# Will this change to a Trainium2 kernel pass its check?

The kernel runs 3 model parts in a row (swinl, fnetl, tinyllama) on the 8 cores of one Trainium2 chip. It is written with Tile and Bass and kept as a source tree under src/, which a build step joins into one file. The check builds it, runs it in the instruction-level simulator with the race detector on, and compares the outputs with a reference. The source before the change passes.

## The change

~~~diff
--- a/src/common/arena.py
+++ b/src/common/arena.py
@@ -3,11 +3,12 @@
     "const": 7680,
     "w_in": 24576,
     "w_o": 9216,
-    "w_mlp1": 73728,
+    "w_mlp1": 9216,
     "w_dft": 32768,
     "w_mlp2": 16384,
+    "w_l3": 69632,
     "x1": 25600,
-    "x2": 22880,
+    "x2": 17760,
 }
 class Arena:
     def __init__(self, nc):
--- a/src/fnetl/first_norm.py
+++ b/src/fnetl/first_norm.py
@@ -9,6 +9,6 @@
     k.at["x1b"] = done
     k.give([done], 4)
     k.at["x1f"] = k.dve.mark(nc.vector.scalar_tensor_tensor(out=t["x1f"][:], in0=t["t1"][:], scalar=t["mv3"][:, 3:4], in1=t["b_a0"][:], op0=OP.mult, op1=OP.add))
-def send(k, a, blocks):
-    rows.send(k, f"x1g{a}", k.t["x1g"], k.t["x1b"], a, blocks, k.at["x1b"])
+def send(k, a, blocks, *after):
+    rows.send(k, f"x1g{a}", k.t["x1g"], k.t["x1b"], a, blocks, k.at["x1b"], *after)
 
--- a/src/fnetl/fourier.py
+++ b/src/fnetl/fourier.py
@@ -3,29 +3,30 @@
     nc, t = k.nc, k.t
     k.take(bank)
     k.pe.wait(k.at[f"xg{n}"], k.at["tT"])
-    out = k.arena.bank(bank)[:, :256].rearrange("p (m c) -> p m c", c=128)
-    for m in range(2):
-        f = 2 * n + m
+    out = k.arena.bank(bank)[:, :384].rearrange("p (m c) -> p m c", c=128)
+    for m in range(3):
+        f = 3 * n + m
         for a in range(3):
             inst = nc.tensor.matmul(out[:, m, :], lhsT=t["xg"][:, a, 128 * f : 128 * f + 128], rhs=t["tT"][:, a].rearrange("p j c -> p (j c)"), start=a == 0, stop=a == 2)
     lane.wait(k.pe.mark(inst))
-    k.at[f"pq{n}"] = copy(k, lane, t["pq"][:, 2 * n : 2 * n + 2].rearrange("p m j c -> p m (j c)"), out)
+    k.at[f"pq{n}"] = copy(k, lane, t["pq"][:, 3 * n : 3 * n + 3].rearrange("p m j c -> p m (j c)"), out)
     k.give([k.at[f"pq{n}"]], bank)
 def residual(k):
     nc, t = k.nc, k.t
     k.take(4)
-    k.pe.wait(k.at["y0_2"])
+    k.pe.wait(k.at["y0c1"])
     y = k.arena.bank(4)
     own, y0 = t["ident"][:, 80:128], t["y0"]
     nc.tensor.matmul(y[0:48, :], lhsT=own, rhs=y0[:, 0:512], start=True, stop=False, skip_group_check=True)
     nc.tensor.matmul(y[64:112, 0:256], lhsT=own, rhs=y0[:, 512:768], start=True, stop=False, skip_group_check=True)
-    nc.tensor.matmul(y[64:112, 256:512], lhsT=own, rhs=y0[:, 0:256], start=False, stop=False, skip_group_check=True)
+    inst = nc.tensor.matmul(y[64:112, 256:512], lhsT=own, rhs=y0[:, 0:256], start=False, stop=False, skip_group_check=True)
+    k.at["y0_read"] = k.pe.mark(inst)
 def channels(k):
     nc, t = k.nc, k.t
     y = k.arena.bank(4)
     for j, name in enumerate(("cos_d", "sin_d")):
         for kt in range(8):
-            k.pe.wait(k.at[f"{name}{kt // 4}"], k.at[f"pq{kt % 6 // 2}"])
+            k.pe.wait(k.at[f"{name}{kt // 4}"], k.at[f"pq{kt % 6 // 3}"])
             for h in range(2):
                 inst = nc.tensor.matmul(
                     y[64 * h : 64 * h + 64, :],
--- a/src/fnetl/mlp.py
+++ b/src/fnetl/mlp.py
@@ -32,7 +32,12 @@
         lane.wait(last[n])
         done.append(copy(k, lane, t["part2"][:, a, 512 * n : 512 * n + 512], k.arena.bank(b0 + n)))
         k.give([done[n]], b0 + n)
-    k.exchange.send(f"red2_{a}", t["red2"][:, a, :], t["part2"][:, a, :], *done, rearrange="R (S b) f -> S (R b) f")
+    k.at[f"part2_{a}"] = done
+    if a == 2:
+        send(k, a)
+def send(k, a, *after):
+    t = k.t
+    k.exchange.send(f"red2_{a}", t["red2"][:, a, :], t["part2"][:, a, :], k.at[f"part2_{a}"], *after, rearrange="R (S b) f -> S (R b) f")
 def second_norm(k, blocks, out, banks):
     nc, t = k.nc, k.t
     b, b_stats = banks
--- a/src/fnetl/plan.py
+++ b/src/fnetl/plan.py
@@ -6,10 +6,11 @@
     ("w_dn2", "w_mlp2", 8192, [128, 4, 1024], BF16),
     ("rows2", "w_mlp2", 0, [1, 4, 1024], BF16),
     ("t_rows", "w_mlp2", 8192, [48, 2, 384], BF16),
-    ("g_a0", "x2", 18432, [128, 512], BF16),
-    ("b_a0", "x2", 19456, [128, 512], BF16),
-    ("g_b0", "x2", 20480, [128, 512], BF16),
-    ("b_b0", "x2", 21504, [128, 512], BF16),
+    ("g_a0", "x2", 12288, [128, 512], BF16),
+    ("b_a0", "x2", 13312, [128, 512], BF16),
+    ("g_b0", "x2", 14336, [128, 512], BF16),
+    ("b_b0", "x2", 15360, [128, 512], BF16),
+    ("y1r", "x2", 16384, [128, 512], BF16),
     ("b_up2b", "const", 5280, [128, 4], BF16),
     ("b_up2", "const", 5312, [128, 4], F32),
     ("st3", "const", 5344, [128, 6], F32),
@@ -17,15 +18,14 @@
     ("tT", "w_o", 0, [128, 3, 2, 64], BF16),
     ("pq", "w_o", 768, [128, 6, 2, 64], BF16),
     ("b_dn2", "w_o", 2304, [1, 1024], BF16),
-    ("xT", "w_in", 0, [128, 8, 3, 128], BF16),
-    ("hid2", "w_in", 6144, [128, 4, 3, 128], BF16),
-    ("part2", "w_in", 9216, [128, 3, 1024], BF16),
-    ("x1f", "w_in", 15360, [128, 512], F32),
-    ("t1", "w_in", 17408, [128, 512], F32),
-    ("x1b", "w_in", 19456, [128, 512], BF16),
-    ("y1c", "w_in", 21248, [128, 512], BF16),
-    ("y1r", "w_in", 22272, [128, 512], BF16),
-    ("x1g", "x2", 0, [128, 3, 1024], BF16),
+    ("x1f", "w_o", 4352, [128, 512], F32),
+    ("x1b", "w_o", 6400, [128, 512], BF16),
+    ("y1c", "w_o", 7424, [128, 512], BF16),
+    ("t1", "w_in", 19200, [128, 512], F32),
+    ("x1g", "w_l3", 45056, [128, 3, 1024], BF16),
+    ("xT", "w_dft", 0, [128, 8, 3, 128], BF16),
+    ("hid2", "w_dft", 6144, [128, 4, 3, 128], BF16),
+    ("part2", "w_dft", 9216, [128, 3, 1024], BF16),
     ("red2", "x1", 7680, [128, 3, 1024], BF16),
     ("y1g", "x1", 13824, [128, 3, 1024], BF16),
 ]
--- a/src/schedule.py
+++ b/src/schedule.py
@@ -51,12 +51,12 @@
     k.stream.until("w_o")
     fnetl_loads.small(k)
     tiny_loads.small(k)
-    k.stream.until("w_up1_3")
+    k.stream.until("cos_d1")
     consts.windows(k)
     fnetl_loads.tables(k)
+    k.at["y0_zero"] = k.pool.mark(nc.gpsimd.memset(t["y0"][:], 0.0))
     attention.run(k)
     nc.scalar.preload_act_table(ACT.Gelu_apprx_tanh)
-    k.stream.until("sin_d1", k.at["mix2"])
     oproj.begin(k)
     mix.transpose(k, 0, 7)
     oproj.add(k, 0)
@@ -65,58 +65,78 @@
     tables.spread(k, (2, 3, 5, 6))
     mix.transpose(k, 2, 7)
     oproj.add(k, 2)
+    k.stream.until("sin_d0", k.at["mix_got2"])
     ln_in.more_columns(k)
-    k.pe.wait(k.at["w_up1_0"])
-    hot = t["w_up1"][:, 0, :512]
+    k.pe.wait(k.at["w_up1"])
+    hot = t["w_up1"][:].rearrange("p k c -> p (k c)")[:, :512]
     warm(k, 6, 7, hot)
     ln_mid.normalize(k)
     ln_mid.transposed(k)
+    ln_mid.send(k, "c")
     consts.pairs(k)
+    fnetl_loads.bias_row(k, k.at["x1_1"])
+    ln_mid.send(k, "d", k.at["h2cg"])
     tables.transpose(k)
-    mlp.up(k, (4, 5, 6, 0))
-    fnetl_loads.bias_row(k, k.at["x1_1"])
-    mlp.down(k, (1, 2, 3))
-    k.stream.until("w_gate0", k.at["y0_2"])
+    warm(k, 12, 7, hot)
+    mlp.up(k, "c", (4, 5, 6))
+    k.stream.until("sin_d1", k.at["h2cg"])
+    mlp.down(k, "c", (0, 2, 4), (k.dve, k.act))
+    for i in range(3):
+        mlp.send(k, "c", i)
+    mlp.up(k, "d", (6, 7))
+    k.dve.wait(k.at["y0_zero"])
+    mlp.finish(k, "c", 0, ((64, 128),))
     fourier.residual(k)
+    mlp.down(k, "d", (6, 2), (k.act, k.act))
+    warm(k, 4, 5, hot)
     fourier.positions(k, 0, 5, k.dve)
     fourier.positions(k, 1, 6, k.act)
-    warm(k, 6, 7, t["w_dn1"][:, 0, :])
-    fourier.positions(k, 2, 5, k.dve)
+    k.stream.until("w_gate0", k.at["xg1"])
+    ln_mid.send(k, "e", k.at["xg1"])
+    for i in range(2):
+        mlp.send(k, "d", i)
     fourier.channels(k)
     first_norm.run(k)
+    mlp.up(k, "e", (6, 7, 0))
+    mlp.down(k, "e", (6, 0, 2), (k.act, k.act))
     first_norm.send(k, 2, 1)
     k.stream.until("w_gate1", k.at["x1b"])
-    warm(k, 8, 7, t["cos_d"][:, 0, :])
     rows.transpose(k, 2, "x1g2", (2, 3))
+    first_norm.send(k, 0, 2, k.at["x1g2_1"])
     mlp2.up(k, 2, 3, (0, 1, 6, 5))
-    first_norm.send(k, 0, 2)
     mlp2.down(k, 2, 2, 4, (k.dve, k.act))
-    k.stream.until("w_up32", k.at["hid2_2_3"])
     for a in range(2):
         rows.transpose(k, a, "x1g0", (2, 3))
+    k.stream.until("w_up32", k.at["hid2_2_3"])
     mlp2.up(k, 0, 2, (6, 7))
+    for i in range(3):
+        mlp.send(k, "e", i, k.at["red2_2"])
     done = mlp2.second_norm(k, (2,), t["y1c"][:], (0, 1))
     k.at["y1c_own"] = done
     rows.send(k, "y1c", t["y1g"], t["y1c"], 2, 1, done)
-    k.stream.until("w_dn3_3", done)
+    k.stream.until("w_dn3_3", done, k.at["xT1_1"])
     mlp2.down(k, 0, 0, 6, (k.act, k.act))
     mlp2.down(k, 1, 0, 6, (k.act, k.act))
+    for a in range(2):
+        mlp2.send(k, a, k.at["y1c_1"])
     inputs.gain(k)
     inputs.transposed(k)
     inputs.scale(k)
     gate_up.matmuls(k, 0)
     gate_up.silu(k, 0)
+    mlp.finish(k, "d", 6, ((0, 32),), k.at["y0_read"])
+    mlp.finish(k, "e", 6, ((32, 64), (64, 80)), k.at["y0_read"])
+    mlp.send_rest(k, k.at["y0d1"], k.at["y0e1"])
     done = mlp2.second_norm(k, (0, 1), t["y1r"][:], (6, 7))
     rows.send(k, "y1r", t["y1g"], t["y1r"], 0, 2, done)
     gate_up.matmuls(k, 1)
     gate_up.silu(k, 1)
-    mlp.send_rest(k, k.at["hid3_1"])
     gate_up.transpose(k, 0)
     down.first_half(k)
     gate_up.transpose(k, 1)
     down.second_half(k)
+    seen(k, "outs0", *(k.at[n] for n in ("y0ng", "xg0", "xg1")))
     seen(k, "outs1", *(k.at[n] for n in ("y1c_0", "y1c_1", "y1r_0", "y1r_1")))
-    seen(k, "outs0", *(k.at[n] for n in ("y0ng", "xg0", "xg1", "xg2")))
     down.finish(k)
     seen(k, "outs2", *(k.at[f"y2g_{n}"] for n in range(4)))
 
--- a/src/shards.py
+++ b/src/shards.py
@@ -11,6 +11,9 @@
         "swinl_w_v": (None, HALF),
         "swinl_b_v": (HALF,),
         "swinl_pos_bias": (HALF, None),
+        "swinl_w_up": (None, ALL),
+        "swinl_b_up": (ALL,),
+        "swinl_w_down": (ALL, None),
         "fnetl_w_m0up": (None, ALL),
         "fnetl_b_m0up": (ALL,),
         "fnetl_w_m0down": (ALL, None),
--- a/src/swinl/config.py
+++ b/src/swinl/config.py
@@ -1,9 +1,8 @@
 D, HEADS, HD = 768, 12, 32
 SCALE = 0.176776695
 EPS = 1e-5
-HIDDEN_TILES = 24
-OUT_CHUNKS = 3
-CHUNK = D // OUT_CHUNKS
+HIDDEN_TILES = 3
+BATCHES = {"c": (5, 8), "d": (0, 2), "e": (2, 5)}
 VW = 33
 COLS = {"g_a": 0, "b_a": 6, "g_m": 12, "b_m": 18, "b_up": 24}
 ROWS = {"b_q": 48, "b_k": 51}
--- a/src/swinl/ln_in.py
+++ b/src/swinl/ln_in.py
@@ -14,7 +14,7 @@
     k.give([k.at["cols_in"]], 2)
 def more_columns(k):
     k.dve.wait(k.at["colb"])
-    k.at["cols"] = k.dve.mark(k.nc.vector.tensor_copy(k.t["cols"][:, 12:48], k.t["colb"][:, 12:48]))
+    k.at["cols"] = k.dve.mark(k.nc.vector.tensor_copy(k.t["cols"][:, 12:27], k.t["colb"][:, 12:27]))
 def col(k, name, i):
     c = COL[name] + i
     return k.t["cols"][:, c : c + 1]
--- a/src/swinl/ln_mid.py
+++ b/src/swinl/ln_mid.py
@@ -1,6 +1,6 @@
 from src.common import norm
 from src.common.types import ACT, BF16, OP
-from src.swinl.config import EPS
+from src.swinl.config import BATCHES, EPS
 from src.swinl.ln_in import col
 def normalize(k):
     nc, t = k.nc, k.t
@@ -31,10 +31,15 @@
             inst = nc.tensor.transpose(pt[:, j, :], xn[:, kt, :], t["ident"][:])
         (k.dve, k.act)[half].wait(k.pe.mark(inst), k.at["cols"])
         banks.append(pt)
-    for j in range(3):
-        a = k.dve.mark(nc.vector.tensor_scalar(out=t["h2T"][:, j, :], in0=banks[0][:, j, :], scalar1=col(k, "g_m", j), scalar2=col(k, "b_m", j), op0=OP.mult, op1=OP.add))
-        b = k.act.mark(nc.scalar.activation(t["h2T"][:, 3 + j, :], banks[1][:, j, :], ACT.Identity, bias=col(k, "b_m", 3 + j), scale=col(k, "g_m", 3 + j)))
-        k.at[f"h2T{j}"], k.at[f"h2T{3 + j}"] = a, b
+    for batch, (lo, hi) in BATCHES.items():
+        for j in range(3):
+            src, dst = [b[:, j, 16 * lo : 16 * hi] for b in banks], t["h2" + batch]
+            a = k.dve.mark(nc.vector.tensor_scalar(out=dst[:, j, :], in0=src[0], scalar1=col(k, "g_m", j), scalar2=col(k, "b_m", j), op0=OP.mult, op1=OP.add))
+            b = k.act.mark(nc.scalar.activation(dst[:, 3 + j, :], src[1], ACT.Identity, bias=col(k, "b_m", 3 + j), scale=col(k, "g_m", 3 + j)))
+        k.at["h2" + batch] = [a, b]
     k.give([a], 2)
     k.give([b], 3)
+def send(k, batch, *after):
+    src, dst = k.t["h2" + batch][:].rearrange("p k c -> p (k c)"), k.t[f"h2{batch}g"][:].rearrange("p r k c -> p r (k c)")
+    k.exchange.send(f"h2{batch}g", dst, src, k.at["h2" + batch], *after, repeat="R p c -> S p R c")
 
--- a/src/swinl/loads.py
+++ b/src/swinl/loads.py
@@ -13,9 +13,7 @@
         src = bass.AP(pb.tensor, pb.offset + 2047 * i + 768, [[1, 32], [4 * 2047, 3], [1, 480]])
         out.append((f"vtab{i}", t["vtab"][32 * i : 32 * i + 32, :, :], src))
     out += [("w_v", t["w_v"][:], runs(ins["swinl_w_v"])), ("w_o", t["w_o"][:], tiled(ins["swinl_w_o"]))]
-    up, down = runs(ins["swinl_w_up"]), runs(ins["swinl_w_down"])
-    out += [(f"w_up1_{i}", t["w_up1"][:, i : i + 1, :], up[:, i : i + 1, :]) for i in range(6)]
-    return out + [(f"w_dn1_{i}", t["w_dn1"][:, 6 * i : 6 * i + 6, :], down[:, 6 * i : 6 * i + 6, :]) for i in range(4)]
+    return out + [("w_up1", t["w_up1"][:], runs(ins["swinl_w_up"])), ("w_dn1", t["w_dn1"][:], runs(ins["swinl_w_down"]))]
 def small(k):
     t, ins = k.t, k.ins
     rows = [(t["rows"][3 * i : 3 * i + 3, :], ins["swinl_" + n].rearrange("(k p) -> k p", p=128)) for i, n in enumerate(ROWS)]
--- a/src/swinl/mlp.py
+++ b/src/swinl/mlp.py
@@ -1,36 +1,60 @@
+from src.common.lanes import copy
 from src.common.types import ACT, OP
-from src.swinl.config import CHUNK, HIDDEN_TILES, OUT_CHUNKS
+from src.swinl.config import BATCHES, HIDDEN_TILES
 from src.swinl.ln_in import col
-from src.swinl.qkv import ORDER
-def up(k, banks):
+def up(k, batch, banks):
     nc, t = k.nc, k.t
+    lo, hi = BATCHES[batch]
+    blocks = hi - lo
     w = t["w_up1"][:].rearrange("p k (c m) -> p k m c", m=HIDDEN_TILES)
+    k.pe.wait(k.at[f"h2{batch}g"], k.at["w_up1"])
     for m in range(HIDDEN_TILES):
         b = banks[m % len(banks)]
         k.take(b)
-        out = k.arena.bank(b)[:, :128]
-        for i, kt in enumerate(ORDER):
-            k.pe.wait(k.at[f"h2T{kt}"], k.at[f"w_up1_{kt}"])
-            inst = nc.tensor.matmul(out, lhsT=w[:, kt, m, :], rhs=t["h2T"][:, kt, :], start=i == 0, stop=i == 5)
+        out = k.arena.bank(b)[:, : 128 * blocks]
+        for kt in range(6):
+            inst = nc.tensor.matmul(out, lhsT=w[:, kt, m, :], rhs=t[f"h2{batch}g"][:, :, kt, :], start=kt == 0, stop=kt == 5)
         k.act.wait(k.pe.mark(inst))
-        k.at[f"hid1_{m}"] = k.act.mark(nc.scalar.activation(t["hid1"][:, m, :], out, ACT.Gelu_apprx_tanh, bias=col(k, "b_up", m)))
-        k.give([k.at[f"hid1_{m}"]], b)
-def down(k, banks):
+        dst = t["hid" + batch][:, m].rearrange("p a (r b) -> p r a b", b=16)
+        src = out.rearrange("p (r a b) -> p r a b", a=blocks, b=16)
+        k.at[f"hid{batch}{m}"] = k.act.mark(nc.scalar.activation(dst, src, ACT.Gelu_apprx_tanh, bias=col(k, "b_up", m)))
+        k.give([k.at[f"hid{batch}{m}"]], b)
+def down(k, batch, banks, lanes):
     nc, t = k.nc, k.t
-    for n in range(OUT_CHUNKS):
-        b, c = banks[n], slice(CHUNK * n, CHUNK * n + CHUNK)
-        k.take(b)
-        out = k.arena.bank(b)[:, :CHUNK]
+    k.pe.wait(k.at["w_dn1"], *(k.at[f"hid{batch}{m}"] for m in range(HIDDEN_TILES)))
+    lo, hi = BATCHES[batch]
+    for i in range(hi - lo):
+        done, b0 = [], banks[i % len(banks)]
+        k.take(b0, b0 + 1)
+        for n, lane in enumerate(lanes):
+            out = k.arena.bank(b0 + n)[:, :384]
+            for m in range(HIDDEN_TILES):
+                inst = nc.tensor.matmul(out, lhsT=t["hid" + batch][:, m, i, :], rhs=t["w_dn1"][:, m, 384 * n : 384 * n + 384], start=m == 0, stop=m == 2)
+            lane.wait(k.pe.mark(inst))
+            done.append(copy(k, lane, t["part" + batch][:, i, 384 * n : 384 * n + 384], out))
+            k.give([done[n]], b0 + n)
+        k.at[f"part{batch}{i}"] = done
+def send(k, batch, i, *after):
+    dst, src = (k.t[name + batch][:, i, :] for name in ("red", "part"))
+    k.exchange.send(f"red{batch}{i}", dst, src, k.at[f"part{batch}{i}"], *after, rearrange="R (S b) f -> S (R b) f")
+def finish(k, batch, b0, rows, *after):
+    nc, t = k.nc, k.t
+    lo, hi = BATCHES[batch]
+    k.take(b0, b0 + 1)
+    for n in range(2):
+        c, out = slice(384 * n, 384 * n + 384), k.arena.bank(b0 + n)[:, :384]
         nc.tensor.matmul(out, lhsT=t["ones"][:], rhs=t["b_dn1"][:, c], start=True, stop=False)
-        for m in range(HIDDEN_TILES):
-            k.pe.wait(k.at[f"hid1_{m}"], k.at[f"w_dn1_{m // 6}"])
-            inst = nc.tensor.matmul(out, lhsT=t["hid1"][:, m, :], rhs=t["w_dn1"][:, m, c], start=False, stop=m == HIDDEN_TILES - 1)
-        k.at["down1"] = k.pe.mark(inst)
-        k.dve.wait(k.at["down1"], k.at["x1s1"])
-        done = k.dve.mark(nc.vector.tensor_tensor(out=t["y0"][:, c], in0=out, in1=t["x1"][:, c], op=OP.add))
-        k.give([done], b)
-        k.at[f"y0_{n}"] = done
-        k.exchange.send(f"xg{n}", t["xg"][:, :, c], t["y0"][80:128, c], done, repeat="R (a b) f -> S (R b) a f", sizes={"a": 3})
+        for g in range(lo, hi):
+            k.pe.wait(k.at[f"red{batch}{g - lo}"])
+            at = 128 - 16 * g
+            inst = nc.tensor.matmul(out, lhsT=t["wsel"][:, at : at + 128], rhs=t["red" + batch][:, g - lo, c], start=False, stop=g == hi - 1)
+        k.dve.wait(k.pe.mark(inst), k.at["x1s1"], *after)
+        for r0, r1 in rows:
+            done = k.dve.mark(nc.vector.tensor_tensor(out=t["y0"][r0:r1, c], in0=out[r0:r1, :], in1=t["x1"][r0:r1, c], op=OP.add))
+        k.give([done], b0 + n)
+        k.at[f"y0{batch}{n}"] = done
+        if batch == "c":
+            k.exchange.send(f"xg{n}", t["xg"][:, :, c], t["y0"][80:128, c], done, repeat="R (a b) f -> S (R b) a f", sizes={"a": 3})
 def send_rest(k, *after):
     k.exchange.send("y0ng", k.t["y0ng"][:], k.t["y0"][:80, :], *after, repeat="R (g b) f -> S (R b) g f", sizes={"g": 5})
 
--- a/src/swinl/plan.py
+++ b/src/swinl/plan.py
@@ -5,8 +5,8 @@
     ("w_v", "w_in", 9216, [128, 6, 384], BF16),
     ("vtab", "w_in", 13824, [128, 3, 480], BF16),
     ("w_o", "w_o", 0, [128, 6, 768], BF16),
-    ("w_up1", "w_mlp1", 0, [128, 6, 3072], BF16),
-    ("w_dn1", "w_mlp1", 36864, [128, 24, 768], BF16),
+    ("w_up1", "w_mlp1", 0, [128, 6, 384], BF16),
+    ("w_dn1", "w_mlp1", 4608, [128, 3, 768], BF16),
     ("colb", "const", 1152, [128, 48], BF16),
     ("rows", "const", 1248, [6, 128], BF16),
     ("cols", "const", 1504, [128, 60], F32),
@@ -33,10 +33,23 @@
     ("b_v", "x1", 24128, [1, 384], BF16),
     ("x1", "x2", 0, [128, 768], F32),
     ("xn2", "x2", 3072, [128, 768], BF16),
-    ("h2T", "x2", 4608, [128, 6, 128], BF16),
-    ("hid1", "x2", 6144, [128, 24, 128], BF16),
-    ("y0", "x2", 12288, [128, 768], BF16),
-    ("xg", "x2", 13824, [128, 3, 768], BF16),
+    ("y0", "x2", 4608, [128, 768], BF16),
+    ("h2c", "x2", 6144, [128, 6, 48], BF16),
+    ("h2d", "x2", 6720, [128, 6, 32], BF16),
+    ("h2e", "x2", 7104, [128, 6, 48], BF16),
+    ("h2cg", "w_l3", 45056, [128, 8, 6, 48], BF16),
+    ("hidc", "w_l3", 49664, [128, 3, 3, 128], BF16),
+    ("partc", "w_l3", 51968, [128, 3, 768], BF16),
+    ("redc", "w_l3", 56576, [128, 3, 768], BF16),
+    ("h2dg", "w_l3", 61184, [128, 8, 6, 32], BF16),
+    ("hidd", "w_l3", 64256, [128, 3, 2, 128], BF16),
+    ("partd", "w_l3", 65792, [128, 2, 768], BF16),
+    ("h2eg", "w_in", 0, [128, 8, 6, 48], BF16),
+    ("hide", "w_in", 4608, [128, 3, 3, 128], BF16),
+    ("parte", "w_in", 6912, [128, 3, 768], BF16),
+    ("rede", "w_in", 11520, [128, 3, 768], BF16),
+    ("redd", "w_in", 16128, [128, 2, 768], BF16),
+    ("xg", "x2", 7680, [128, 3, 768], BF16),
     ("y0ng", "x1", 0, [128, 5, 768], BF16),
 ]
 
--- a/src/tinyllama/plan.py
+++ b/src/tinyllama/plan.py
@@ -1,20 +1,20 @@
 from src.common.types import BF16, F32
 PLAN = [
-    ("w_gate", "w_mlp1", 0, [128, 16, 704], BF16),
-    ("w_up3", "w_mlp1", 22528, [128, 16, 704], BF16),
-    ("w_dn3", "w_mlp1", 45056, [128, 6, 2048], BF16),
+    ("w_gate", "w_l3", 0, [128, 16, 704], BF16),
+    ("w_up3", "w_l3", 22528, [128, 16, 704], BF16),
+    ("w_dn3", "w_l3", 45056, [128, 6, 2048], BF16),
     ("g_colb", "const", 7168, [128, 16], BF16),
     ("g_col", "const", 7424, [128, 16], F32),
     ("ms", "const", 7488, [128, 8], F32),
-    ("hT3", "w_dft", 0, [128, 16, 128], BF16),
-    ("th", "w_dft", 4096, [128, 704], F32),
-    ("gated", "w_dft", 6912, [128, 704], F32),
-    ("hid3", "w_dft", 9728, [128, 704], BF16),
-    ("hidT3", "w_dft", 11136, [128, 6, 128], BF16),
-    ("part3", "w_dft", 12672, [128, 2048], BF16),
-    ("red3", "w_dft", 16768, [128, 2048], BF16),
-    ("y2", "w_dft", 20864, [128, 512], BF16),
-    ("square", "w_dft", 21888, [128, 1024], BF16),
+    ("hT3", "w_dft", 15360, [128, 16, 128], BF16),
+    ("th", "w_dft", 19456, [128, 704], F32),
+    ("gated", "w_dft", 22272, [128, 704], F32),
+    ("hid3", "w_dft", 25088, [128, 704], BF16),
+    ("hidT3", "w_dft", 26496, [128, 6, 128], BF16),
+    ("part3", "w_dft", 28032, [128, 2048], BF16),
+    ("red3", "w_in", 0, [128, 2048], BF16),
+    ("y2", "w_in", 21248, [128, 512], BF16),
+    ("square", "w_in", 22272, [128, 1024], BF16),
     ("y2g", "x1", 19968, [128, 2048], BF16),
 ]
 
~~~

## Review

The change moves the swinl MLP from full weights on each core to sharded weights with exchanges, and it resizes the arena regions w_mlp1 and x2, adds w_l3, and lays out other tiles in w_in and w_dft. Which files does src/ hold, so that the allocator, the exchange code and the stream of loads can be found?

~~~text
$ wc -l src/*
    1 src/NAME
  206 src/build.py
   36 src/common/arena.py
   46 src/common/consts.py
   12 src/common/exchange.py
   36 src/common/kernel.py
   22 src/common/lanes.py
   19 src/common/norm.py
   41 src/common/stream.py
    3 src/common/types.py
    4 src/common/warm.py
    5 src/fnetl/config.py
   13 src/fnetl/first_norm.py
   38 src/fnetl/fourier.py
   25 src/fnetl/loads.py
   53 src/fnetl/mlp.py
   25 src/fnetl/norm.py
   31 src/fnetl/plan.py
   19 src/fnetl/rows.py
   26 src/fnetl/tables.py
    6 src/main.py
  121 src/schedule.py
   20 src/shards.py
  121 src/swinl/attention.py
   10 src/swinl/config.py
   48 src/swinl/ln_in.py
   39 src/swinl/ln_mid.py
   26 src/swinl/loads.py
   26 src/swinl/mix.py
   35 src/swinl/mlp.py
   23 src/swinl/oproj.py
   41 src/swinl/plan.py
   43 src/swinl/qkv.py
    4 src/tinyllama/config.py
   41 src/tinyllama/down.py
   42 src/tinyllama/gate_up.py
   40 src/tinyllama/inputs.py
   16 src/tinyllama/loads.py
   19 src/tinyllama/plan.py
 1382 total
~~~

The listing shows src/common/exchange.py with 12 lines, and the change adds many calls of its send. Which queue and semaphores does each exchange use, and what does it wait for before it writes?

~~~text
$ cat -n src/common/exchange.py | sed -n '1,12p'
1	class Exchange:
2	    def __init__(self, k):
3	        self.k, self.n = k, 0
4	    def send(self, name, dst, src, *after, **form):
5	        k, tc = self.k, self.k.tc
6	        got, sent = tc.alloc_semaphore(f"got_{self.n}", fresh=True), tc.alloc_semaphore(f"sent_{self.n}")
7	        self.n += 1
8	        k.pool.wait(*after)
9	        i = k.nc.gpsimd.remote_dma_broadcast_einops(dst, src, remote_sem=got, local_sem=sent, **form)
10	        k.at[name] = got, i.ins.remote_sem_inc()
11	        k.sent.append((sent, k.nc.gpsimd.remote_dma_broadcast_local_sem_inc))
12	        return k.sent[-1]
~~~

The listing shows src/common/kernel.py with 36 lines, where the kernel object k is likely defined. What do take, give, at, and the engine lanes do there?

~~~text
$ cat -n src/common/kernel.py | sed -n '1,36p'
1	from src.common.arena import Arena
2	from src.common.exchange import Exchange
3	from src.common.lanes import Lane
4	from src.common.stream import Side, Stream
5	class Kernel:
6	    def __init__(self, tc, ins):
7	        self.tc, self.nc, self.ins = tc, tc.nc, ins
8	        nc = tc.nc
9	        self.pe, self.act, self.dve = Lane(tc, nc.tensor, "pe"), Lane(tc, nc.scalar, "act"), Lane(tc, nc.vector, "dve")
10	        self.pool, self.sp = Lane(tc, nc.gpsimd, "pool"), Lane(tc, nc.sync, "sp")
11	        self.arena = Arena(nc)
12	        self.t, self.at, self.sent = {}, {}, []
13	        self.bank_free = {b: () for b in range(8)}
14	        self.stream, self.exchange = Stream(self), Exchange(self)
15	        self.act_side, self.pool_side, self.sp_side = Side(self, self.act, "aside"), Side(self, self.pool, "pside"), Side(self, self.sp, "sside")
16	    def put(self, plan):
17	        for name, zone, offset, shape, dtype in plan:
18	            self.t[name] = self.arena.put(name, zone, offset, shape, dtype)
19	    def take(self, *banks):
20	        for b in banks:
21	            self.pe.wait(*self.bank_free[b])
22	    def give(self, marks, *banks):
23	        for b in banks:
24	            self.bank_free[b] = tuple(marks)
25	    def close(self, done, early):
26	        for sem, n in self.sent:
27	            self.pool.wait((sem, n))
28	        self.pool.mark(self.nc.gpsimd.memset(self.t["tiny"][:, 2:3], 0.0))
29	        for name in early:
30	            for other in self.arena.aliases(name):
31	                early = {**early, other: early[name]}
32	        rest = [t[:] for n, t in self.t.items() if n not in early]
33	        for lane in (self.pe, self.act, self.dve, self.pool):
34	            done[lane.sem, lane.n] = list(rest)
35	        for name, (sem, n) in early.items():
36	            done.setdefault((sem, n), []).append(self.t[name][:])
~~~

The listing shows src/common/stream.py with 41 lines, and the change moves several stream.until lines. On which queue do the loads run, in what order, and what does until wait for before a load writes?

~~~text
$ cat -n src/common/stream.py | sed -n '1,41p'
1	RING = 8
2	PIECE = 4096
3	class Stream:
4	    def __init__(self, k):
5	        self.k, self.n, self.queue = k, 0, []
6	        self.ring = [k.tc.alloc_semaphore(f"load_{i}") for i in range(RING)]
7	    def add(self, loads):
8	        for name, dst, src in loads:
9	            rows = dst.shape[1] if len(dst.shape) == 3 else 1
10	            step = rows
11	            while step > 1 and 2 * step * dst.shape[-1] > PIECE:
12	                step = -(-step // 2)
13	            for lo in range(0, rows, step):
14	                hi = min(lo + step, rows)
15	                part = (dst, src) if rows == 1 else (dst[:, lo:hi, :], src[:, lo:hi, :])
16	                self.queue.append((name if hi == rows else None, *part))
17	    def until(self, last, *after):
18	        k = self.k
19	        k.sp.wait(*after)
20	        while True:
21	            name, dst, src = self.queue.pop(0)
22	            i, turn = self.n % RING, self.n // RING
23	            self.n += 1
24	            if turn:
25	                k.sp.wait((self.ring[i], 16 * turn))
26	            k.nc.sync.dma_start(out=dst, in_=src).then_inc(self.ring[i], 16)
27	            self.pieces = getattr(self, "pieces", []) + [(self.ring[i], 16 * (turn + 1))]
28	            if name:
29	                k.at[name], self.pieces = self.pieces, []
30	            if name == last:
31	                return
32	class Side:
33	    def __init__(self, k, lane, name):
34	        self.k, self.lane, self.name, self.n = k, lane, name, 0
35	    def load(self, parts, *after):
36	        sem = self.k.tc.alloc_semaphore(f"{self.name}_{self.n}")
37	        self.n += 1
38	        self.lane.wait(*after)
39	        for dst, src in parts:
40	            self.lane.e.dma_start(out=dst, in_=src).then_inc(sem, 16)
41	        return sem, 16 * len(parts)
~~~

Lines 1, 6 and 22 to 27 of stream.py show a ring of eight load semaphores for loads on the sync queue, and exchange.py shows that a send waits on the pool engine. Hazards to settle: new overlaps in w_in, w_dft and w_l3; y0_zero against y0; lost waits before remote writes; pool order. Which tiles and live bytes does src/swinl/plan.py hold?

~~~text
$ cat -n src/swinl/plan.py | sed -n '1,41p'
1	from src.common.types import BF16, F32
2	PLAN = [
3	    ("w_q", "w_in", 0, [128, 6, 384], BF16),
4	    ("w_k", "w_in", 4608, [128, 6, 384], BF16),
5	    ("w_v", "w_in", 9216, [128, 6, 384], BF16),
6	    ("vtab", "w_in", 13824, [128, 3, 480], BF16),
7	    ("w_o", "w_o", 0, [128, 6, 768], BF16),
8	    ("w_up1", "w_mlp1", 0, [128, 6, 3072], BF16),
9	    ("w_dn1", "w_mlp1", 36864, [128, 24, 768], BF16),
10	    ("colb", "const", 1152, [128, 48], BF16),
11	    ("rows", "const", 1248, [6, 128], BF16),
12	    ("cols", "const", 1504, [128, 60], F32),
13	    ("b_o", "const", 1760, [1, 768], BF16),
14	    ("b_dn1", "const", 3296, [1, 768], BF16),
15	    ("st1", "const", 4832, [128, 2, 12], F32),
16	    ("mv1", "const", 4928, [128, 2, 4], F32),
17	    ("mx", "const", 4960, [128, 6, 4], F32),
18	    ("rs", "const", 5056, [128, 3, 8], F32),
19	    ("st2", "const", 5152, [128, 12], F32),
20	    ("mv2", "const", 5216, [128, 4], F32),
21	    ("xw", "w_in", 16704, [128, 2, 768], BF16),
22	    ("p", "w_in", 19776, [128, 2, 4, 256], BF16),
23	    ("xn", "x1", 0, [128, 2, 768], BF16),
24	    ("hT", "x1", 3072, [128, 6, 256], BF16),
25	    ("qT", "x1", 6144, [128, 3, 256], BF16),
26	    ("kT", "x1", 7680, [128, 3, 256], BF16),
27	    ("v", "x1", 9216, [128, 2, 12, 33], BF16),
28	    ("pT", "x1", 10816, [128, 2, 8, 128], BF16),
29	    ("mix", "x1", 14912, [128, 3, 2, 128], BF16),
30	    ("mix_got", "x1", 17984, [128, 3, 2, 128], BF16),
31	    ("mixT", "x1", 19520, [128, 2, 3, 4, 32], BF16),
32	    ("x_got", "x1", 21056, [128, 2, 768], BF16),
33	    ("b_v", "x1", 24128, [1, 384], BF16),
34	    ("x1", "x2", 0, [128, 768], F32),
35	    ("xn2", "x2", 3072, [128, 768], BF16),
36	    ("h2T", "x2", 4608, [128, 6, 128], BF16),
37	    ("hid1", "x2", 6144, [128, 24, 128], BF16),
38	    ("y0", "x2", 12288, [128, 768], BF16),
39	    ("xg", "x2", 13824, [128, 3, 768], BF16),
40	    ("y0ng", "x1", 0, [128, 5, 768], BF16),
41	]
~~~

The swinl plan puts w_q, w_k, w_v, vtab, xw and p in w_in up to byte 23872, where the change now puts h2eg, hide, parte, rede and redd. What does src/fnetl/plan.py place in x1, x2 and w_dft beside the moved tiles?

~~~text
$ cat -n src/fnetl/plan.py | sed -n '1,31p'
1	from src.common.types import BF16, F32
2	PLAN = [
3	    ("cos_d", "w_dft", 0, [128, 8, 1024], BF16),
4	    ("sin_d", "w_dft", 16384, [128, 8, 1024], BF16),
5	    ("w_up2", "w_mlp2", 0, [128, 8, 512], BF16),
6	    ("w_dn2", "w_mlp2", 8192, [128, 4, 1024], BF16),
7	    ("rows2", "w_mlp2", 0, [1, 4, 1024], BF16),
8	    ("t_rows", "w_mlp2", 8192, [48, 2, 384], BF16),
9	    ("g_a0", "x2", 18432, [128, 512], BF16),
10	    ("b_a0", "x2", 19456, [128, 512], BF16),
11	    ("g_b0", "x2", 20480, [128, 512], BF16),
12	    ("b_b0", "x2", 21504, [128, 512], BF16),
13	    ("b_up2b", "const", 5280, [128, 4], BF16),
14	    ("b_up2", "const", 5312, [128, 4], F32),
15	    ("st3", "const", 5344, [128, 6], F32),
16	    ("mv3", "const", 5376, [128, 8], F32),
17	    ("tT", "w_o", 0, [128, 3, 2, 64], BF16),
18	    ("pq", "w_o", 768, [128, 6, 2, 64], BF16),
19	    ("b_dn2", "w_o", 2304, [1, 1024], BF16),
20	    ("xT", "w_in", 0, [128, 8, 3, 128], BF16),
21	    ("hid2", "w_in", 6144, [128, 4, 3, 128], BF16),
22	    ("part2", "w_in", 9216, [128, 3, 1024], BF16),
23	    ("x1f", "w_in", 15360, [128, 512], F32),
24	    ("t1", "w_in", 17408, [128, 512], F32),
25	    ("x1b", "w_in", 19456, [128, 512], BF16),
26	    ("y1c", "w_in", 21248, [128, 512], BF16),
27	    ("y1r", "w_in", 22272, [128, 512], BF16),
28	    ("x1g", "x2", 0, [128, 3, 1024], BF16),
29	    ("red2", "x1", 7680, [128, 3, 1024], BF16),
30	    ("y1g", "x1", 13824, [128, 3, 1024], BF16),
31	]
~~~

xT, hid2 and part2 now lie over cos_d. What names and waits do rows.send and rows.transpose in src/fnetl/rows.py set, so that x1g2_1, x1g0_1, xT1_1 and y1c_1 can be placed?

~~~text
$ cat -n src/fnetl/rows.py | sed -n '1,19p'
1	from src.common.lanes import copy
2	from src.common.types import BF16
3	def send(k, name, dst, src, a, blocks, *after):
4	    for h in range(2):
5	        lo, n = 64 * h + 16 * a, 16 * blocks
6	        out = dst[:, a : a + blocks, 512 * h : 512 * h + 512]
7	        k.exchange.send(f"{name}_{h}", out, src[lo : lo + n, :], *after, repeat="R (a b) f -> S (R b) a f", sizes={"a": blocks})
8	def transpose(k, a, name, banks):
9	    nc, t = k.nc, k.t
10	    for h, lane in enumerate((k.dve, k.act)):
11	        k.take(banks[h])
12	        k.pe.wait(k.at[f"{name}_{h}"])
13	        pt = k.arena.bank(banks[h], dtype=BF16)[:, :512].rearrange("p (c r) -> p c r", r=128)
14	        x = t["x1g"][:, a, 512 * h : 512 * h + 512].rearrange("p (q c) -> p c q", c=4)
15	        for c in range(4):
16	            inst = nc.tensor.transpose(pt[:, c, :], x[:, c, :], t["ident"][:])
17	        lane.wait(k.pe.mark(inst))
18	        k.at[f"xT{a}_{h}"] = copy(k, lane, t["xT"][:, 4 * h : 4 * h + 4, a, :], pt)
19	        k.give([k.at[f"xT{a}_{h}"]], banks[h])
~~~

rows.py lines 9 to 19 put xT1_1 after both halves of the transposes on the tensor engine, so w_dn3 waits for the reads of x1g there. What do up, down and second_norm in src/fnetl/mlp.py wait for, and which banks do they take and give?

~~~text
$ cat -n src/fnetl/mlp.py | sed -n '1,53p'
1	from src.common.lanes import copy
2	from src.common.types import ACT, OP
3	from src.fnetl import norm
4	from src.fnetl.config import HIDDEN_TILES
5	def up(k, lo, hi, banks):
6	    nc, t = k.nc, k.t
7	    w_up = t["w_up2"][:].rearrange("p k (c m) -> p k m c", m=4)
8	    k.pe.wait(k.at["w_up2_0"], k.at["w_up2_1"], *(k.at[f"xT{a}_{h}"] for a in range(lo, hi) for h in range(2)))
9	    for m in range(HIDDEN_TILES):
10	        b = banks[m % len(banks)]
11	        k.take(b)
12	        out = k.arena.bank(b)[:, : 128 * (hi - lo)]
13	        for kt in range(8):
14	            inst = nc.tensor.matmul(out, lhsT=w_up[:, kt, m, :], rhs=t["xT"][:, kt, lo:hi, :].rearrange("p a r -> p (a r)"), start=kt == 0, stop=kt == 7)
15	        k.act.wait(k.pe.mark(inst), k.at["tT"])
16	        dst = t["hid2"][:, m, lo:hi, :].rearrange("p a r -> p (a r)")
17	        k.at[f"hid2_{lo}_{m}"] = k.act.mark(nc.scalar.activation(dst, out, ACT.Gelu_apprx_tanh, bias=t["b_up2"][:, m : m + 1]))
18	        k.give([k.at[f"hid2_{lo}_{m}"]], b)
19	def down(k, a, lo, b0, lanes):
20	    nc, t = k.nc, k.t
21	    k.take(b0, b0 + 1)
22	    k.pe.wait(k.at["w_dn2"])
23	    last = []
24	    for m in range(HIDDEN_TILES):
25	        k.pe.wait(k.at[f"hid2_{lo}_{m}"])
26	        for n in range(2):
27	            inst = nc.tensor.matmul(k.arena.bank(b0 + n), lhsT=t["hid2"][:, m, a, :], rhs=t["w_dn2"][:, m, 512 * n : 512 * n + 512], start=m == 0, stop=m == 3)
28	            if m == 3:
29	                last.append(k.pe.mark(inst))
30	    done = []
31	    for n, lane in enumerate(lanes):
32	        lane.wait(last[n])
33	        done.append(copy(k, lane, t["part2"][:, a, 512 * n : 512 * n + 512], k.arena.bank(b0 + n)))
34	        k.give([done[n]], b0 + n)
35	    k.exchange.send(f"red2_{a}", t["red2"][:, a, :], t["part2"][:, a, :], *done, rearrange="R (S b) f -> S (R b) f")
36	def second_norm(k, blocks, out, banks):
37	    nc, t = k.nc, k.t
38	    b, b_stats = banks
39	    k.take(b)
40	    v = k.arena.bank(b)
41	    k.pe.wait(k.at["b_dn2"])
42	    for h in range(2):
43	        nc.tensor.matmul(v[64 * h : 64 * h + 64, :], lhsT=t["ones"][:, :64], rhs=t["b_dn2"][:, 512 * h : 512 * h + 512], start=True, stop=False, skip_group_check=True)
44	    for a in blocks:
45	        k.pe.wait(k.at[f"red2_{a}"])
46	        for h in range(2):
47	            at = 128 - 16 * a
48	            inst = nc.tensor.matmul(v[64 * h : 64 * h + 64, :], lhsT=t["wsel"][:, at : at + 64], rhs=t["red2"][:, a, 512 * h : 512 * h + 512], start=False, stop=a == blocks[-1], skip_group_check=True)
49	    k.dve.wait(k.pe.mark(inst), k.at["x1f"])
50	    m = k.dve.then(nc.vector.tensor_tensor(out=t["t1"][:], in0=v, in1=t["x1f"][:], op=OP.add))
51	    k.give([m], b)
52	    rstd = norm.stats(k, t["t1"][:], b_stats, m)
53	    return norm.apply(k, out, t["t1"][:], "g_b0", "b_b0", rstd)
~~~

Does second_norm's y1c, through red2_2, tell that partd was already read by its own send? Which lines of docs/ state what an arrival or a later send proves about the source of an earlier broadcast?

~~~text
$ grep -rnE '(broadcast_einops|local_sem|remote send|sends?).*(order|prove|read|overwrit|reuse|sourc)' docs
(library or docs, not printed)
~~~

docs/trainium-docs/engines/05-dma-engines.md line 510 is about reading data that another core sent; it does not say what a later send proves about the source of an earlier one. Does src/tinyllama/loads.py let w_dn3_2 or w_dn3_3 cover the bytes 65792 to 68864 of w_l3 where partd lies?

~~~text
$ cat -n src/tinyllama/loads.py | sed -n '1,16p'
1	from src.swinl.loads import tiled
2	def stream_down(k):
3	    t, src, out = k.t, k.ins["tinyllama_w_down"], []
4	    for i, (lo, hi) in enumerate(((0, 2), (2, 4), (4, 5))):
5	        out.append((f"w_dn3_{i}", t["w_dn3"][:, lo:hi, :], tiled(src[128 * lo : 128 * hi, :])))
6	    return out + [("w_dn3_3", t["w_dn3"][:64, 5, :], src[640:, :])]
7	def stream_gate_up(k):
8	    t, ins, out = k.t, k.ins, []
9	    for i in range(4):
10	        for name, src in (("w_gate", "tinyllama_w_gate"), ("w_up3", "tinyllama_w_up")):
11	            rows = ins[src][:, :].rearrange("(h p k) n -> h p k n", h=2, p=128)[i // 2, :, 4 * (i % 2) : 4 * (i % 2) + 4, :]
12	            out.append((f"{name}{i}", t[name][:, 4 * i : 4 * i + 4, :], rows))
13	    return out
14	def small(k):
15	    src = k.ins["tinyllama_g_m"].rearrange("(h p k) -> p h k", h=2, p=128)
16	    k.at["g_colb"] = k.sp_side.load([(k.t["g_colb"][:].rearrange("p (h k) -> p h k", h=2), src)])
~~~

tinyllama/loads.py line 6 puts w_dn3_3 at w_l3 bytes 65536 to 69632 on partitions 0 to 63, across partd's 65792 to 68864, and its wait names no redd mark. Does docs/trainium-docs/engines/05-dma-engines.md let a later transfer on the same ring prove that an earlier one has read its source?

~~~text
$ grep -rnE 'prefix|earlier descriptor|earlier (DMA|transfer|read)|(reads?|complete|completes|finish).*(in order|out of order|same ring)|ordering rule' docs/trainium-docs/engines/05-dma-engines.md
(library or docs, not printed)
~~~

docs/trainium-docs/engines/05-dma-engines.md line 425 says that inside one queue of one DMA engine a later descriptor's completion proves an earlier one's reads, though not its writes, and that DMAs on different engines have no order, so partd may be covered if later sends share every ring and a remote core reports back. Do all users of the exchange in src/ wait for a local send semaphore before sources are reused, and does mix_got2 exist?

~~~text
$ grep -rnE 'exchange\.send|mix_got|\.sent|x_got|rows\.send|local_sem' src
src/swinl/mix.py:13:    k.exchange.send(f"mix_got{m}", t["mix_got"][:, m], t["mix"][:, m], k.at[f"mix{m}"], rearrange="R (S b) i c -> S (R b) i c")
src/swinl/mix.py:17:    k.pe.wait(k.at[f"mix_got{m}"])
src/swinl/mix.py:20:        inst = nc.tensor.transpose(pt[:, i, :], t["mix_got"][:, m, i, :], t["ident"][:])
src/swinl/mlp.py:33:        k.exchange.send(f"xg{n}", t["xg"][:, :, c], t["y0"][80:128, c], done, repeat="R (a b) f -> S (R b) a f", sizes={"a": 3})
src/swinl/mlp.py:35:    k.exchange.send("y0ng", k.t["y0ng"][:], k.t["y0"][:80, :], *after, repeat="R (g b) f -> S (R b) g f", sizes={"g": 5})
src/swinl/plan.py:30:    ("mix_got", "x1", 17984, [128, 3, 2, 128], BF16),
src/swinl/plan.py:32:    ("x_got", "x1", 21056, [128, 2, 768], BF16),
src/swinl/oproj.py:4:    k.pe.wait(k.at["colb"], k.at["consts"], k.at["x_got"])
src/swinl/oproj.py:9:            nc.tensor.matmul(out, lhsT=t["own_x"][:, h, :], rhs=t["x_got"][:, h, c], start=False, stop=False)
src/schedule.py:49:    k.exchange.send("x_got", t["x_got"][:], t["xw"][:], k.at["x0"], k.at["x1"], rearrange="R (S b) h f -> S (R b) h f")
src/schedule.py:100:    rows.send(k, "y1c", t["y1g"], t["y1c"], 2, 1, done)
src/schedule.py:110:    rows.send(k, "y1r", t["y1g"], t["y1r"], 0, 2, done)
src/common/exchange.py:9:        i = k.nc.gpsimd.remote_dma_broadcast_einops(dst, src, remote_sem=got, local_sem=sent, **form)
src/common/exchange.py:11:        k.sent.append((sent, k.nc.gpsimd.remote_dma_broadcast_local_sem_inc))
src/common/exchange.py:12:        return k.sent[-1]
src/common/kernel.py:12:        self.t, self.at, self.sent = {}, {}, []
src/common/kernel.py:26:        for sem, n in self.sent:
src/tinyllama/down.py:25:        k.exchange.send(f"red3_{n}", t["red3"][:, c], t["part3"][:, c], done, rearrange="R (S b) f -> S (R b) f")
src/tinyllama/down.py:41:        k.exchange.send(f"y2g_{n}", t["y2g"][:, 512 * n : 512 * n + 512], t["y2"][32 * n : 32 * n + 16, :], done, repeat="R b f -> S (R b) f")
src/fnetl/mlp.py:35:    k.exchange.send(f"red2_{a}", t["red2"][:, a, :], t["part2"][:, a, :], *done, rearrange="R (S b) f -> S (R b) f")
src/fnetl/rows.py:7:        k.exchange.send(f"{name}_{h}", out, src[lo : lo + n, :], *after, repeat="R (a b) f -> S (R b) a f", sizes={"a": blocks})
src/fnetl/first_norm.py:13:    rows.send(k, f"x1g{a}", k.t["x1g"], k.t["x1b"], a, blocks, k.at["x1b"])
~~~

The grep showed the send lines and no use of the value that exchange.py line 12 returns, so kernel.py lines 26 and 27 hold the waits on local semaphores, at close; mix_got2 exists. One hazard stays unclosed: does the check report w_dn3_3 against the sends of partd, or does ring order excuse them?

## Verdict

1. The change shards the swinl MLP and moves tiles.
2. redd, rede and h2eg reuse w_in. Their sends follow xg1; oproj.py line 4 waits for x_got before that chain, so xw was read. red3 over h2eg follows red2_2, which follows up e on the tensor engine.
3. xT, hid2 and part2 lie over cos_d; their copies follow the transposes, which stand after channels. x1g over h2cg and hidc follows x1b, hence xg1 and finish c everywhere.
4. y0 rows below 80 are zeroed before finish c; finish d and e wait for y0_read.
5. Pool order has no cycle in the lines read: each wait names an earlier send or a mark ahead of it.
6. partd lies at w_l3 65792 to 68864. w_dn3_3 writes row 5, 45056 + 5 * 4096 = 65536 to 69632, on partitions 0 to 63. The load waits for y1c's done and xT1_1. The redd arrivals are first waited for in finish d, whose result goes out with y0ng, so they do not order the load; sent is waited for at close. partc is covered by xg1.
7. Docs let a later completion within one queue of one DMA engine prove earlier reads; whether the detector applies it across these sends was not shown, so this stays open. It weighs most: a data race is likely.

Forecast: data race.

## The check

~~~text
tile_stack_swinl_fnetl_tinyllama.py: 37 modules, 1283 lines
E   concourse.bass_interp.WorkerRaceCondition: Worker process crashed during simulation: 1 (exit code 1), 2 (exit code 1), 3 (exit code 1), 4 (exit code 1), 5 (exit code 1), 6 (exit code 1), 7 (exit code 1), 8 (exit code 1)
E   Worker 1 raised bass_rust.RaceCondition: Single-core race (core 0)
E   WRITE(timed_kernel/w_dn3_185) without proper synchronization with prior op READ(timed_kernel/partd_147) that updates sent_12 to 16, but this WRITE only waited on sent_12 >= 0. The prior op reads the source of core 0's remote-DMA group 12: 8 of 8 directions arrived; core 0 semaphore 144: arrival value 2, this WRITE is ordered after 0; core 5 semaphore 144: arrival value 4, this WRITE is ordered after 0; core 4 semaphore 144: arrival value 4, this WRITE is ordered after 0; core 7 semaphore 144: arrival value 4, this WRITE is ordered after 0; core 6 semaphore 144: arrival value 4, this WRITE is ordered after 0; core 1 semaphore 144: arrival value 4, this WRITE is ordered after 0; core 3 semaphore 144: arrival value 4, this WRITE is ordered after 0; core 2 semaphore 144: arrival value 6, this WRITE is ordered after 0 (semaphore values counted in increments since the start of the program). The current op is SDMA packets on HWDGE queue of SP (qSPDynamicHW) engines 0,1,2,3,4,5,6,7,8,9,10,11,12,13,14,15 (#59 on engine 0).
E   Prior Instruction I-1167 :  PL RemoteDMABroadcastHostgenTriggerAnt wait:S[act_lane]>=52 out=[dt.bfloat16@timed_kernel/redd_152_set:[[1536, 128], [1, 768]]] in=[dt.bfloat16@timed_kernel/partd_147_set:[[1536, 128], [1, 768]]] contiguous_bytes=1536 remote_sem=144 remote_sem_name=got_12 local_sem_update=SyncUpdate(sync_type='semaphore', id=145, ant_name='sent_12', update_mode='sem-add-imm', update_value=16, update_reg=None) src_stride_d=4194304 src_stride_i=262144 src_stride_j=0 dst_stride_s=4194304 dst_stride_i=262144 dst_stride_j=0 dim_i=16 dim_j=1 dst_shared=False cce=0 cce_dtype=0 replica_group_size=8 port_peer_only=False  layer=timed_kernel
E   Current Instruction I-1527 :  SP DMACopy wait:S[load_4]>=96 out=[dt.bfloat16@timed_kernel/w_dn3_185_set+10240:[[12288, 64], [1, 2048]]] in=[dt.bfloat16@tinyllama_w_down_set+1310720:[[2048, 64], [1, 2048]]] queue=qSPDynamicHW mode=Copy oob_is_err=True cce_op=AluOpType.bypass single_packet=False ant_dge_precooked=False  update:S[load_4]+=16 layer=timed_kernel
E   Prior READ AP: PhysicalAccessPattern(ap=[[1536, 16], [1, 768]], offset=0, dtype=dt.bfloat16, dynamic_ap_info=None, memref='timed_kernel/partd_147', memsetref='timed_kernel/partd_147_set', shape_register=None, bass_ap=None)
E   Current WRITE AP: PhysicalAccessPattern(ap=[[12288, 64], [1, 2048]], offset=10240, dtype=dt.bfloat16, dynamic_ap_info=None, memref='timed_kernel/w_dn3_185', memsetref='timed_kernel/w_dn3_185_set', shape_register=None, bass_ap=None)
E   Shadow view of prior READ:891
E   Shadow view of current WRITE:1278
E   Prior Instruction Traceback:
E     File "test_sim_stack_swinl_fnetl_tinyllama.py", line 1161, in test_tile_stack_swinl_fnetl_tinyllama
E       _rtest()
E     File "test_sim_stack_swinl_fnetl_tinyllama.py", line 867, in test_tile_stack_swinl_fnetl_tinyllama
E       _ret = tile_stack_swinl_fnetl_tinyllama_kernel(tc, ins, outs)
E     File "src/main.py:6, in tile_stack_swinl_fnetl_tinyllama_kernel
E       schedule__run(tc, ins, outs)
E     File "src/schedule.py:24, in schedule__run
E       schedule__body(k)
E     File "src/schedule.py:97, in schedule__body
E       swinl_mlp__send(k, "d", i)
E     File "src/swinl/mlp.py:39, in swinl_mlp__send
E       k.exchange.send(f"red{batch}{i}", dst, src, k.at[f"part{batch}{i}"], *after, rearrange="R (S b) f -> S (R b) f")
E     File "src/common/exchange.py:9, in send
E       i = k.nc.gpsimd.remote_dma_broadcast_einops(dst, src, remote_sem=got, local_sem=sent, **form)
E     File "concourse/bass.py", line 830, in remote_dma_broadcast_einops
E   Current Instruction Traceback:
E     File "test_sim_stack_swinl_fnetl_tinyllama.py", line 1161, in test_tile_stack_swinl_fnetl_tinyllama
E       _rtest()
E     File "test_sim_stack_swinl_fnetl_tinyllama.py", line 867, in test_tile_stack_swinl_fnetl_tinyllama
E       _ret = tile_stack_swinl_fnetl_tinyllama_kernel(tc, ins, outs)
E     File "src/main.py:6, in tile_stack_swinl_fnetl_tinyllama_kernel
E       schedule__run(tc, ins, outs)
E     File "src/schedule.py:24, in schedule__run
E       schedule__body(k)
E     File "src/schedule.py:117, in schedule__body
E       k.stream.until("w_dn3_3", done, k.at["xT1_1"])
E     File "src/common/stream.py:26, in until
E       k.nc.sync.dma_start(out=dst, in_=src).then_inc(self.ring[i], 16)
E   caused by RuntimeError: in instruction I-1527: OpDebugInfo(OpDebugInfoData { op_name: None, tensorizer_id: None, filename: Some("tile_stack_swinl_fnetl_tinyllama.py"), lineno: Some(107), bass_funcname: Some("common_stream__Stream.until"), kernel_name: Some("test_tile_stack_swinl_fnetl_tinyllama:timed_kernel"), 
E   (The other workers' errors are in this exception's `raised`, and on stderr.)
1 failed
~~~

## Finding the cause

The check answered that ring order does not excuse it: w_dn3_3 at schedule.py line 117 overwrites partd while the send with sent_12 counts as still reading. Do the other workers in check.log name the same pair, or another tile as well?

~~~text
$ grep -rnE 'without proper synchronization|raised bass_rust|semaphore race|SemaphoreRace' check.log
543:E   Worker 1 raised bass_rust.RaceCondition: Single-core race (core 0)
544:E   WRITE(timed_kernel/w_dn3_185) without proper synchronization with prior op READ(timed_kernel/partd_147) that updates sent_12 to 16, but this WRITE only waited on sent_12 >= 0. The prior op reads the source of core 0's remote-DMA group 12: 8 of 8 directions arrived; core 0 semaphore 144: arrival value 2, this WR
~~~

Does open_sends.py let an engine other than GpSimd wait for a send's local semaphore?

~~~text
$ grep -rnE 'local_sem|waited|GpSimd|other engine' lib/concourse/open_sends.py
(library or docs, not printed)
~~~

Which lines of the changed src/ hold the send in swinl/mlp.py and the stream line before w_dn3_3?

~~~text
$ grep -rnE 'w_dn3_3|mlp\.send|k\.exchange\.send\(f.red|partd' src
src/swinl/mlp.py:39:    k.exchange.send(f"red{batch}{i}", dst, src, k.at[f"part{batch}{i}"], *after, rearrange="R (S b) f -> S (R b) f")
src/swinl/plan.py:46:    ("partd", "w_l3", 65792, [128, 2, 768], BF16),
src/schedule.py:85:        mlp.send(k, "c", i)
src/schedule.py:97:        mlp.send(k, "d", i)
src/schedule.py:113:        mlp.send(k, "e", i, k.at["red2_2"])
src/schedule.py:117:    k.stream.until("w_dn3_3", done, k.at["xT1_1"])
src/schedule.py:129:    mlp.send_rest(k, k.at["y0d1"], k.at["y0e1"])
src/tinyllama/down.py:25:        k.exchange.send(f"red3_{n}", t["red3"][:, c], t["part3"][:, c], done, rearrange="R (S b) f -> S (R b) f")
src/tinyllama/loads.py:6:    return out + [("w_dn3_3", t["w_dn3"][:64, 5, :], src[640:, :])]
src/fnetl/mlp.py:40:    k.exchange.send(f"red2_{a}", t["red2"][:, a, :], t["part2"][:, a, :], k.at[f"part2_{a}"], *after, rearrange="R (S b) f -> S (R b) f")
~~~

The log printed one report, worker 1's, which names w_dn3 over partd with sent_12; kernel.py line 27 still makes Pool wait for the local counts at close. Does a wait on both local semaphores of batch d before the load remove the report?

The race detector names the w_dn3_3 load, issued at src/schedule.py line 117, against the read of partd by the first batch d send, src/schedule.py line 97, with local semaphore sent_12. The new plan puts partd at w_l3 bytes 65792 to 68864; w_dn3_3 writes 65536 to 69632 on partitions 0 to 63. The load waits for y1c's done and xT1_1. Neither is ordered behind the end of that send: the receivers first wait for redd in mlp.finish, which comes later, and the sender's wait for sent_12 stands in Kernel.close. The message says the write is ordered after sent_12 >= 0 while the send raises it to 16. The new place of partd in src/swinl/plan.py set this off.

~~~diff
--- a/src/schedule.py
+++ b/src/schedule.py
@@ -114,7 +114,7 @@
     done = mlp2.second_norm(k, (2,), t["y1c"][:], (0, 1))
     k.at["y1c_own"] = done
     rows.send(k, "y1c", t["y1g"], t["y1c"], 2, 1, done)
-    k.stream.until("w_dn3_3", done, k.at["xT1_1"])
+    k.stream.until("w_dn3_3", done, k.at["xT1_1"], k.at["sentd0"], k.at["sentd1"])
     mlp2.down(k, 0, 0, 6, (k.act, k.act))
     mlp2.down(k, 1, 0, 6, (k.act, k.act))
     for a in range(2):
--- a/src/swinl/mlp.py
+++ b/src/swinl/mlp.py
@@ -36,7 +36,7 @@
         k.at[f"part{batch}{i}"] = done
 def send(k, batch, i, *after):
     dst, src = (k.t[name + batch][:, i, :] for name in ("red", "part"))
-    k.exchange.send(f"red{batch}{i}", dst, src, k.at[f"part{batch}{i}"], *after, rearrange="R (S b) f -> S (R b) f")
+    k.at[f"sent{batch}{i}"] = k.exchange.send(f"red{batch}{i}", dst, src, k.at[f"part{batch}{i}"], *after, rearrange="R (S b) f -> S (R b) f")
 def finish(k, batch, b0, rows, *after):
     nc, t = k.nc, k.t
     lo, hi = BATCHES[batch]
~~~

The sync engine waits for the full local counts of both batch d sends before it loads over partd, so this report should go. Both sends are issued before x1g2, so no cycle is expected. The kernel likely passes; a race later in the run remains possible, since the failed run ended at this load.

~~~text
tile_stack_swinl_fnetl_tinyllama.py: 37 modules, 1283 lines
Relative error of output 0 in the simulator: 4.184e-03
Relative error of output 1 in the simulator: 5.141e-03
Relative error of output 2 in the simulator: 6.487e-03
1 passed
~~~

The fix was run again with one part left out at a time (lines of the changed kernel):
- src/schedule.py:117: needed; without it: E   concourse.bass_interp.WorkerRaceCondition: Worker process crashed during simulation: 1 (exit code 1), 2 (exit code 1), 3 (exit code 1), 4 (exit code 1), 5 (exit code 1), 6 (exit code 1), 7 (exit c
- src/swinl/mlp.py:39: needed; without it: E   KeyError: 'sentd0'

## Why

The change places partd in w_l3 at bytes 65792 to 68864 (src/swinl/plan.py), across row 5 of w_dn3, bytes 65536 to 69632 (src/tinyllama/plan.py), which w_dn3_3 fills on partitions 0 to 63. Before that load, src/schedule.py line 117 waited for y1c's done and xT1_1. Neither ordered it behind the first batch d send from line 97: the race detector reported the write to w_dn3 against the read of partd, ordered only after sent_12 >= 0 where the send raises it to 16. With waits for sentd0 and sentd1 added the check passed, and without that change of line 117 it failed with WorkerRaceCondition; the two waits were not tried apart. In these runs a load over a send's source failed where its waits did not order it behind that send's read, and held where it also waited for the local counts of the sends from those bytes.

Read before the verdict: src/common/exchange.py:1-12, src/common/kernel.py:1-36, src/common/stream.py:1-41, src/swinl/plan.py:1-41, src/fnetl/plan.py:1-31, src/fnetl/rows.py:1-19, src/fnetl/mlp.py:1-53, src/tinyllama/loads.py:1-16.
